# Will this change to a Trainium2 kernel pass its check?

The kernel runs 3 model parts in a row (unet, rnnt, qwen05) on the 8 cores of one Trainium2 chip. It is written with Tile and Bass and kept as a source tree under src/, which a build step joins into one file. The check builds it, runs it in the instruction-level simulator with the race detector on, and compares the outputs with a reference. The source before the change passes.

## The change

~~~diff
--- a/src/qwen05/fold.py
+++ b/src/qwen05/fold.py
@@ -4,17 +4,18 @@
 def run(k, p, h, gain=None):
     nc, pair, last = k.nc, k.arena.pairs[1], gain is None
     then = norm.Nothing() if last else norm.Beside(k, p, h, gain)
-    act, out = ({}, h.h) if last else ({"act": [h.x, h.sq, h.norm], "pool": then.pool}, h.x)
+    act = {} if last else {"act": [h.x, h.sq, h.norm], "pool": then.pool}
     with order.section(k, pe=[p.fold, *h.parts, pair], dve=[pair, h.x, *then.dve] + [h.h] * last, **act) as s:
+        ps = pair[0 : 2 * cf.ROWS, 0, 0 : cf.WIDE]
         for i in range(2):
-            for b in range(2):
-                ps, cols = pair[0 : cf.ROWS, b, 0 : cf.WIDE], slice(b * cf.WIDE, (b + 1) * cf.WIDE)
-                mm = nc.tensor.matmul(ps, lhsT=p.fold[:, i, :], rhs=h.parts[i][:, cols], start=i == 0, stop=i == 1)
-                if i:
-                    s.dve.wait(s.pe, s.pe.up(mm))
-                    s.dve.up(nc.vector.tensor_add(out[:, cols], ps, h.x[:, cols]))
-        if not last:
-            then.behind(s, norm.squares(k, s, h, (1, 2)))
+            for b, rows in norm.BOTH:
+                mm = nc.tensor.matmul(ps[rows, :], lhsT=p.fold[:, i, :], rhs=h.parts[i][:, b * cf.WIDE : (b + 1) * cf.WIDE], start=i == 0, stop=i == 1)
+        s.dve.wait(s.pe, s.pe.up(mm))
+        if last:
+            for b, rows in norm.BOTH:
+                s.dve.up(nc.vector.tensor_add(h.h[:, b * cf.WIDE : (b + 1) * cf.WIDE], ps[rows, :], h.x[rows, :]))
+        else:
+            then.behind(s, norm.squares(k, s, h, s.dve.up(nc.vector.tensor_add(h.x[:], ps, h.x[:]))))
     if not last:
         norm.send(k, h)
 
--- a/src/qwen05/layer.py
+++ b/src/qwen05/layer.py
@@ -11,7 +11,7 @@
 def run(k, p, weights, sums, during):
     a, b = p.halves
     for h in (a, b):
-        norm.run(k, p, h, 0, sums)
+        norm.first(k, p, h, sums)
     during(0, "start")
     for i, w in enumerate(weights):
         if i == 0:
--- a/src/qwen05/load.py
+++ b/src/qwen05/load.py
@@ -1,5 +1,6 @@
 from concourse import bass
 from src.common.stream import Load, whole
+from src.qwen05 import config as cf
 TILES = "(k p) c -> p k c"
 def heads(k):
     return k.pid % 7
@@ -27,6 +28,7 @@
         loads.append(Load(p.rows, p.rows[2 * i + 1 : 2 * i + 2, :], ins["b_k"][i : i + 1, :]))
         loads.append(Load(p.bv, p.bv[:, i, :], ins["b_v"][i].partition_broadcast(128)))
     for n, (name, i) in enumerate((("g_a", 0), ("g_m", 0), ("g_a", 1), ("g_m", 1))):
-        loads.append(Load(p.gains, p.gains[:, n, :], ins[name][i].partition_broadcast(32)))
+        for b in range(2):
+            loads.append(Load(p.gains, p.gains[32 * b : 32 * b + 32, n, :], ins[name][i, cf.WIDE * b : cf.WIDE * (b + 1)].partition_broadcast(32)))
     return [loads + [whole(t, ins[n][:, :].rearrange("(i p) c -> p i c", p=128)) for t, n in zip(p.angles, ("cos", "sin"))]]
 
--- a/src/qwen05/mixed.py
+++ b/src/qwen05/mixed.py
@@ -1,4 +1,3 @@
-from src.common import matmul
 from src.common import turn
 from src.qwen05 import config as cf
 from src.qwen05 import norm
@@ -8,13 +7,12 @@
     with norm.section(k, then, pe, [h.x, h.sq, h.norm], [turned, pair, h.mixt, h.x]) as s:
         s.dve.wait(s.pe, s.pe.up(turn.blocks(k, bank, [h.mixes[:, r, :] for r in range(cf.HEADS)], n)))
         s.pe.wait(s.dve, s.dve.up(nc.vector.tensor_copy(h.mixt[:].rearrange("p r t -> p (r t)"), turn.view(bank, 128, n * cf.HEADS))))
-        outs = [pair[0:n, b, 0 : cf.WIDE] for b in range(2)]
-        done = [s.pe.up(mm) for mm in matmul.wide(k, outs, w.o, h.mixt, cf.HEADS, cf.WIDE)]
-        for b in range(2):
-            cols = slice(b * cf.WIDE, (b + 1) * cf.WIDE)
-            s.dve.wait(s.pe, done[b])
-            s.dve.up(nc.vector.tensor_add(h.x[:, cols], outs[b], h.x[:, cols]))
-        then.behind(s, norm.squares(k, s, h, (2, 3)))
+        ps = pair[0 : 2 * n, 0, 0 : cf.WIDE]
+        for r in range(cf.HEADS):
+            for b, rows in norm.BOTH:
+                mm = nc.tensor.matmul(ps[rows, :], lhsT=h.mixt[:, r, :], rhs=w.o[:, r, b * cf.WIDE : (b + 1) * cf.WIDE], start=r == 0, stop=r == cf.HEADS - 1)
+        s.dve.wait(s.pe, s.pe.up(mm))
+        then.behind(s, norm.squares(k, s, h, s.dve.up(nc.vector.tensor_add(h.x[:], ps, h.x[:]))))
     if then.pool:
         norm.send(k, h)
 
--- a/src/qwen05/norm.py
+++ b/src/qwen05/norm.py
@@ -3,12 +3,10 @@
 from src.common import roots
 from src.qwen05 import config as cf
 ALU, ACTF = mybir.AluOpType, mybir.ActivationFunctionType
+BOTH = ((0, slice(0, cf.ROWS)), (1, slice(cf.ROWS, 2 * cf.ROWS)))
 def squares(k, s, h, ready):
-    for b in range(2):
-        cols = slice(b * cf.WIDE, (b + 1) * cf.WIDE)
-        s.act.wait(s.dve, ready[b])
-        n = s.act.up(k.nc.scalar.activation(out=h.sq[:, cols], in_=h.x[:, cols], func=ACTF.Square, accum_out=h.norm[:, b : b + 1]))
-    return n
+    s.act.wait(s.dve, ready)
+    return s.act.up(k.nc.scalar.activation(out=h.sq[:], in_=h.x[:], func=ACTF.Square, accum_out=h.norm[:, 0:1]))
 class Beside:
     def __init__(self, k, p, h, gain):
         self.k, self.p, self.h, self.gain = k, p, h, gain
@@ -20,13 +18,21 @@
     def step(self, s, step):
         v, h, n = self.k.nc.vector, self.h, self.h.norm
         if step == 0:
-            s.dve.wait(s.dve, s.dve.up(v.tensor_scalar(out=n[:, 2:3], in0=n[:, 0:1], scalar1=1.0 / cf.C, scalar2=cf.EPS, op0=ALU.mult, op1=ALU.add)))
-            s.pool.wait(s.dve, s.dve.up(v.tensor_scalar(out=n[:, 3:4], in0=n[:, 1:2], scalar1=1.0 / cf.C, scalar2=n[:, 2:3], op0=ALU.mult, op1=ALU.add)))
-            self.rooted = roots.inverse(self.k, s, n[:, 4:5], n[:, 3:4])
+            for b, rows in BOTH:
+                s.dve.up(v.tensor_copy(n[rows, 1:2], n[BOTH[1 - b][1], 0:1]))
+            self.root(s)
         elif step == 1:
             s.dve.wait(s.pool, self.rooted)
-            done = s.dve.up(v.scalar_tensor_tensor(out=h.h[:], in0=h.x[:], scalar=n[:, 4:5], in1=self.p.gains[:, self.gain, :], op0=ALU.mult, op1=ALU.mult))
+            for b, rows in BOTH:
+                done = s.dve.up(v.scalar_tensor_tensor(
+                    out=h.h[:, b * cf.WIDE : (b + 1) * cf.WIDE], in0=h.x[rows, :], scalar=n[rows, 4:5], in1=self.p.gains[rows, self.gain, :], op0=ALU.mult, op1=ALU.mult))
             s.finished(s.dve, done, h.h)
+    def root(self, s):
+        v, n = self.k.nc.vector, self.h.norm
+        s.dve.up(v.tensor_scalar(out=n[:, 2:3], in0=n[:, 0:1], scalar1=1.0 / cf.C, scalar2=cf.EPS, op0=ALU.mult, op1=ALU.add))
+        s.dve.own()
+        s.pool.wait(s.dve, s.dve.up(v.tensor_scalar(out=n[:, 3:4], in0=n[:, 1:2], scalar1=1.0 / cf.C, scalar2=n[:, 2:3], op0=ALU.mult, op1=ALU.add)))
+        self.rooted = roots.inverse(self.k, s, n[:, 4:5], n[:, 3:4])
 class Nothing:
     dve = pool = ()
     def step(self, s, step):
@@ -38,13 +44,13 @@
 def send(k, h):
     for i, out in enumerate(h.hrows):
         k.x.gather(out[:], h.h[16 * i : 16 * i + 16, :], "R s c -> S (R s) c")
-def run(k, p, h, gain, sums=None):
-    alone = Beside(k, p, h, gain)
-    with order.section(k, dve=alone.dve + ([sums] if sums else []), pool=alone.pool) as s:
-        if sums:
-            at = cf.ROWS * h.g
-            s.dve.wait(s.dve, s.dve.up(k.nc.vector.tensor_copy(h.norm[:, 0:2], sums[at : at + cf.ROWS, :])))
-        for step in (0, 1):
-            alone.step(s, step)
+def first(k, p, h, sums):
+    alone, at = Beside(k, p, h, 0), cf.ROWS * h.g
+    with order.section(k, dve=[*alone.dve, sums], pool=alone.pool) as s:
+        for _, rows in BOTH:
+            s.dve.up(k.nc.vector.tensor_copy(h.norm[rows, 0:2], sums[at : at + cf.ROWS, :]))
+        s.dve.own()
+        alone.root(s)
+        alone.step(s, 1)
     send(k, h)
 
--- a/src/qwen05/plan.py
+++ b/src/qwen05/plan.py
@@ -12,8 +12,8 @@
     def __init__(self, put, first, shared, slots, g):
         self.g, self.tiles = g, (2 * g, 2 * g + 1)
         name = lambda n: f"q{'ab'[g]}_{n}"
-        self.x, self.h = put(name("x"), [cf.ROWS, cf.C], F32), put(name("h"), [cf.ROWS, cf.C], BF16)
-        self.sq, self.norm = put(name("sq"), [cf.ROWS, cf.C], BF16), put(name("norm"), [cf.ROWS, 8], F32)
+        self.x, self.h = put(name("x"), [2 * cf.ROWS, cf.WIDE], F32), put(name("h"), [cf.ROWS, cf.C], BF16)
+        self.sq, self.norm = put(name("sq"), [2 * cf.ROWS, cf.WIDE], BF16), put(name("norm"), [2 * cf.ROWS, 8], F32)
         self.hrows = [first(name(f"hrows{t}"), [128, cf.C], BF16) for t in range(2)]
         self.ht = put(name("ht"), [128, 7, cf.HALF], BF16)
         self.raw = [put(name(f"raw{i}"), [128, cf.HALF], BF16) for i in range(2)]
@@ -35,7 +35,7 @@
         self.mask, self.perm = put("q_mask", [128, 128], BF16), put("q_perm", [128, 128], BF16)
         self.same, self.fold = put("q_same", [128, 16], F32), put("q_fold", [128, 2, cf.ROWS], BF16)
         self.cos, self.sin = put("q_cos", [128, cf.T], BF16), put("q_sin", [128, cf.T], BF16)
-        self.gains = put("q_gains", [cf.ROWS, 4, cf.C], BF16)
+        self.gains = put("q_gains", [2 * cf.ROWS, 4, cf.WIDE], BF16)
         self.bv = put("q_bv", [128, 2, 128], BF16)
         self.rows, self.cols = put("q_rows", [4, 128], BF16), put("q_cols", [128, 4], F32)
         put = k.arena.region("angles")
--- a/src/rnnt/down.py
+++ b/src/rnnt/down.py
@@ -22,8 +22,10 @@
         s.act.up(nc.scalar.activation(out=p.hn[:, cols], in_=p.yrows[:, cols], func=ACTF.Square, accum_out=p.sums[:, i : i + 1]))
         s.act.own()
     for x, at in zip(xs, (0, 32)):
-        s.dve.up(nc.vector.tensor_copy(x[:, 0:640], p.yrows[at : at + 32, :]))
-        s.pool.up(nc.gpsimd.tensor_copy(x[:, 640:896], p.yrows[at : at + 32, 0:256]))
+        rows = p.yrows[at : at + 32, :]
+        s.dve.up(nc.vector.tensor_copy(x[0:32, :], rows[:, 0:448]))
+        s.dve.up(nc.vector.tensor_copy(x[32:64, 0:192], rows[:, 448:640]))
+        s.pool.up(nc.gpsimd.tensor_copy(x[32:64, 192:448], rows[:, 0:256]))
 def send(k, p):
     with order.section(k, dve=[p.yrows, p.yout]) as s:
         s.dve.up(k.nc.vector.tensor_copy(p.yout[:], p.yrows[:]))
~~~

## Review

In src/qwen05/plan.py the change lays x and sq out as two 32-row halves of 448 columns and gives norm 64 rows of 8 columns. This look is to find out which files exist under src and where the arena and order helpers lie.

~~~text
$ wc -l src/*
    1 src/NAME
  206 src/build.py
   49 src/common/arena.py
   63 src/common/attend.py
    6 src/common/columns.py
   21 src/common/consts.py
   30 src/common/exchange.py
   12 src/common/fill.py
   38 src/common/groupnorm.py
   22 src/common/kernel.py
   10 src/common/matmul.py
   31 src/common/order.py
    3 src/common/roots.py
   30 src/common/stream.py
    9 src/common/turn.py
    6 src/main.py
   20 src/qwen05/columns.py
   14 src/qwen05/config.py
   12 src/qwen05/down.py
    2 src/qwen05/finish.py
   19 src/qwen05/fold.py
   24 src/qwen05/heads.py
   47 src/qwen05/layer.py
   31 src/qwen05/load.py
   19 src/qwen05/mixed.py
   49 src/qwen05/norm.py
   51 src/qwen05/plan.py
   34 src/qwen05/project.py
   39 src/qwen05/tables.py
   30 src/qwen05/up.py
   13 src/rnnt/config.py
   30 src/rnnt/down.py
   18 src/rnnt/drive.py
   12 src/rnnt/first.py
   26 src/rnnt/layer.py
   23 src/rnnt/load.py
   45 src/rnnt/lstm.py
   33 src/rnnt/plan.py
   22 src/rnnt/project.py
   33 src/rnnt/up.py
   56 src/schedule.py
   18 src/shards.py
   10 src/unet/config.py
   14 src/unet/conv.py
    6 src/unet/enter.py
   29 src/unet/heads.py
   24 src/unet/layer.py
   24 src/unet/leave.py
   26 src/unet/load.py
   47 src/unet/norms.py
   40 src/unet/plan.py
   52 src/unet/project.py
 1529 total
~~~

The listing shows src/common/order.py with 31 lines and src/common/arena.py with 49 lines. This look is to find out what section, wait, up and own do to semaphores.

~~~text
$ cat -n src/common/order.py | sed -n '1,31p'
1	from contextlib import contextmanager
2	class Line:
3	    def __init__(self, tc, engine, name):
4	        self.engine, self.sem, self.n = engine, tc.alloc_semaphore(name), 0
5	    def up(self, inst):
6	        inst.then_inc(self.sem, 1)
7	        self.n += 1
8	        return self.n
9	    def wait(self, other, n):
10	        if n > 0:
11	            self.engine.wait_ge(other.sem, n)
12	    def own(self):
13	        self.wait(self, self.n)
14	class Lines:
15	    def __init__(self, tc):
16	        nc = tc.nc
17	        self.pe, self.act, self.dve = Line(tc, nc.tensor, "pe"), Line(tc, nc.scalar, "act"), Line(tc, nc.vector, "dve")
18	        self.pool = Line(tc, nc.gpsimd, "pool")
19	        self.early = []
20	    def finished(self, line, n, *tensors):
21	        self.early.append((line, n, tensors))
22	@contextmanager
23	def section(k, **uses):
24	    done, lines = {}, k.lines
25	    lines.early = []
26	    for name in uses:
27	        getattr(lines, name).n = 0
28	    with k.tc.tile_critical(done=done):
29	        yield lines
30	        for line, n, tensors in [(getattr(lines, e), getattr(lines, e).n, t) for e, t in uses.items()] + lines.early:
31	            done.setdefault((line.sem, n), []).extend(t[:] for t in tensors)
~~~

src/common/arena.py likely places the tiles. This look is to find out how regions are sized, what shares bytes, and how the pairs banks are made.

~~~text
$ cat -n src/common/arena.py | sed -n '1,49p'
1	from concourse import mybir
2	F32, BF16 = mybir.dt.float32, mybir.dt.bfloat16
3	BYTES = {F32: 4, BF16: 2}
4	BANK = 512
5	KB = 1024
6	SIZE = 207 * KB + 512
7	REGIONS = {
8	    "consts": (0, 1.75),
9	    "tables": (1.75, 12.5),
10	    "unet weights": (12.5, 27.5),
11	    "rnnt rows": (12.5, 15.25),
12	    "qwen first": (15.25, 22.5),
13	    "rnnt weights": (27.5, 109),
14	    "unet gathers": (54, 62),
15	    "unet convs": (62, 68.5),
16	    "qwen weights 1": (27.5, 70.5),
17	    "qwen half 0": (70.75, 97.75),
18	    "qwen shared": (97.75, 109),
19	    "qwen half 1": (109, 141.5),
20	    "unet work": (109, 145.5),
21	    "rnnt work": (109, 141.5),
22	    "rnnt vectors": (145.5, 151.5),
23	    "rnnt slots": (141.5, 151.75),
24	    "unet slots": (151.75, 161.75),
25	    "qwen weights 0": (162, 205),
26	    "zeros": (162, 164),
27	    "angles": (205, 207.5),
28	    "qwen slots": (162, 190),
29	}
30	class Arena:
31	    def __init__(self, tc):
32	        self.nc = tc.nc
33	        self.slab = self.nc.alloc_sbuf_tensor("arena", [128, SIZE], mybir.dt.uint8)
34	        self.base = self.nc.sbuf_base - SIZE
35	        self.pairs = [self.nc.alloc_psum_tensor(f"banks{i}", [128, 2, BANK], F32) for i in range(4)]
36	    def banks(self, n):
37	        return self.pairs[n // 2][:, n % 2, :]
38	    def region(self, name):
39	        return Region(self, *(int(kb * KB) for kb in REGIONS[name]))
40	class Region:
41	    def __init__(self, arena, at, end):
42	        self.arena, self.at, self.end = arena, at, end
43	    def __call__(self, name, shape, dtype):
44	        size = BYTES[dtype]
45	        for n in shape[1:]:
46	            size *= n
47	        at, self.at = self.at, self.at + -(-size // 32) * 32
48	        assert at % 32 == 0 and self.at <= self.end, (name, self.at / KB, self.end / KB)
49	        return self.arena.nc.alloc_sbuf_tensor_at(name, list(shape), dtype, offset=self.arena.base + at)
~~~

The listing shows src/qwen05/plan.py with 51 lines. This look is to find out which regions hold x, h, sq, norm and gains, and what first and put mean there.

~~~text
$ cat -n src/qwen05/plan.py | sed -n '1,51p'
1	from src.common.arena import BF16, F32
2	from src.qwen05 import config as cf
3	class Weights:
4	    def __init__(self, k, i):
5	        put = k.arena.region(f"qwen weights {i}")
6	        self.layer = i
7	        self.q, self.k, self.v = (put(f"q{i}_w{n}", [128, 7, 128], BF16) for n in "qkv")
8	        self.o = put(f"q{i}_wo", [128, 7, cf.C], BF16)
9	        self.gate, self.up = put(f"q{i}_wg", [128, 7, cf.HID], BF16), put(f"q{i}_wu", [128, 7, cf.HID], BF16)
10	        self.down = put(f"q{i}_wd", [128, 5, cf.C], BF16)
11	class Half:
12	    def __init__(self, put, first, shared, slots, g):
13	        self.g, self.tiles = g, (2 * g, 2 * g + 1)
14	        name = lambda n: f"q{'ab'[g]}_{n}"
15	        self.x, self.h = put(name("x"), [cf.ROWS, cf.C], F32), put(name("h"), [cf.ROWS, cf.C], BF16)
16	        self.sq, self.norm = put(name("sq"), [cf.ROWS, cf.C], BF16), put(name("norm"), [cf.ROWS, 8], F32)
17	        self.hrows = [first(name(f"hrows{t}"), [128, cf.C], BF16) for t in range(2)]
18	        self.ht = put(name("ht"), [128, 7, cf.HALF], BF16)
19	        self.raw = [put(name(f"raw{i}"), [128, cf.HALF], BF16) for i in range(2)]
20	        self.t1 = [put(name(f"t1{i}"), [128, cf.HALF], BF16) for i in range(2)]
21	        self.t2 = [put(name(f"t2{i}"), [128, cf.HALF], BF16) for i in range(2)]
22	        self.q, self.k = put(name("q"), [128, cf.HALF], BF16), put(name("k"), [128, cf.HALF], BF16)
23	        self.v = put(name("v"), [128, 2, 128], BF16)
24	        self.soft = put(name("soft"), [128, 4, 4], F32)
25	        self.mix = [put(name(f"mix{t}"), [128, 128], BF16) for t in range(2)]
26	        self.mixes, self.mixt = shared(name("mixes"), [cf.ROWS, 8, 128], BF16), put(name("mixt"), [128, 7, cf.ROWS], BF16)
27	        self.hid = put(name("hid"), [128, 5, cf.HALF], BF16)
28	        self.part = [put(name(f"part{t}"), [128, cf.C], BF16) for t in range(2)]
29	        self.parts = [shared(name(f"parts{t}"), [128, cf.C], BF16) for t in range(2)]
30	        self.slots = slots(name("slots"), [cf.ROWS, 8, cf.C], BF16)
31	        self.shared = [*self.hrows, self.mixes, *self.parts, self.slots]
32	class Plan:
33	    def __init__(self, k):
34	        put = k.arena.region("tables")
35	        self.mask, self.perm = put("q_mask", [128, 128], BF16), put("q_perm", [128, 128], BF16)
36	        self.same, self.fold = put("q_same", [128, 16], F32), put("q_fold", [128, 2, cf.ROWS], BF16)
37	        self.cos, self.sin = put("q_cos", [128, cf.T], BF16), put("q_sin", [128, cf.T], BF16)
38	        self.gains = put("q_gains", [cf.ROWS, 4, cf.C], BF16)
39	        self.bv = put("q_bv", [128, 2, 128], BF16)
40	        self.rows, self.cols = put("q_rows", [4, 128], BF16), put("q_cols", [128, 4], F32)
41	        put = k.arena.region("angles")
42	        self.angles = [put(f"q_angle{i}", [128, 4, 32], BF16) for i in range(2)]
43	        self.angles4 = [put(f"q_angle4{i}", [128, 4, 4, 32], BF16) for i in range(2)]
44	        places = [k.arena.region(f"qwen half {g}") for g in range(2)]
45	        put = places[1]
46	        self.p = [put(f"q_p{i}", [128, 512], BF16) for i in range(2)]
47	        self.pt = [put(f"q_pt{i}", [128, 512], BF16) for i in range(2)]
48	        self.sg = [put(f"q_sg{i}", [128, cf.HALF], F32) for i in range(2)]
49	        others = [k.arena.region(f"qwen {name}") for name in ("first", "shared", "slots")]
50	        self.halves = [Half(place, *others, g) for g, place in enumerate(places)]
51	        self.shared = [t for h in self.halves for t in h.shared]
~~~

order.py declares used tiles as done at each section's end; arena.py overlays regions, with qwen half 0 at 70.75 KB inside rnnt weights; plan.py puts x first in region qwen half 0 and behind p, pt and sg in half 1. Hazards to settle: shared bytes in rows 32 to 63, lost waits, counts. What do the writers in src/rnnt/down.py declare and wait for?

~~~text
$ cat -n src/rnnt/down.py | sed -n '1,30p'
1	from concourse import mybir
2	from src.common import matmul
3	from src.common import order
4	from src.rnnt import config as cf
5	ACTF = mybir.ActivationFunctionType
6	def uses(k, p, xs):
7	    pair = k.arena.pairs[0]
8	    return dict(pe=[p.w_down, p.hid, pair], act=[p.sums, p.hn, p.yrows], dve=[pair, p.xb, p.yrows, *xs], pool=[*xs, p.yrows])
9	def emit(k, s, p, xs, hid):
10	    nc, pair = k.nc, k.arena.pairs[0]
11	    outs = [pair[0 : cf.ROWS, b, 0 : cf.HALF] for b in range(2)]
12	    for line, n in hid:
13	        s.pe.wait(line, n)
14	    done = [s.pe.up(mm) for mm in matmul.wide(k, outs, p.w_down, p.hid, cf.UP, cf.HALF)]
15	    s.dve.own()
16	    for b in range(2):
17	        s.dve.wait(s.pe, done[b])
18	        n = s.dve.up(nc.vector.tensor_add(p.yrows[:, b * cf.HALF : (b + 1) * cf.HALF], outs[b], p.xb[:, b, :]))
19	    for line in (s.act, s.dve, s.pool):
20	        line.wait(s.dve, n)
21	    for i, cols in enumerate((slice(0, 640), slice(0, 256))):
22	        s.act.up(nc.scalar.activation(out=p.hn[:, cols], in_=p.yrows[:, cols], func=ACTF.Square, accum_out=p.sums[:, i : i + 1]))
23	        s.act.own()
24	    for x, at in zip(xs, (0, 32)):
25	        s.dve.up(nc.vector.tensor_copy(x[:, 0:640], p.yrows[at : at + 32, :]))
26	        s.pool.up(nc.gpsimd.tensor_copy(x[:, 640:896], p.yrows[at : at + 32, 0:256]))
27	def send(k, p):
28	    with order.section(k, dve=[p.yrows, p.yout]) as s:
29	        s.dve.up(k.nc.vector.tensor_copy(p.yout[:], p.yrows[:]))
30	    k.x.gather(p.slots[:], p.yout[:], "R t c -> S t R c")
~~~

src/rnnt/down.py lines 24 to 26 fill x on DVE and Pool after both wait for the DVE count at line 20, and xs are declared at line 8. Hazards added: literal counts, and two 32-row matmul outputs in one bank. The overlay remains open: the rnnt work region starts at 109 KB as half 1 does. Which rnnt tiles lie under x at half 1?

~~~text
$ cat -n src/rnnt/plan.py | sed -n '1,33p'
1	from src.common.arena import BF16, F32
2	from src.rnnt.config import VECTORS
3	COUNT = sum(n for _, n in VECTORS)
4	class Plan:
5	    def __init__(self, k):
6	        put = k.arena.region("rnnt weights")
7	        self.w_in, self.w_back = put("r_win", [128, 5, 2560], BF16), put("r_wback", [128, 5, 2560], BF16)
8	        self.w_o = put("r_wo", [128, 5, 640], BF16)
9	        self.w_up, self.w_down = put("r_wup", [128, 5, 1280], BF16), put("r_wdown", [128, 10, 640], BF16)
10	        put = k.arena.region("rnnt vectors")
11	        self.rows, self.cols = put("r_rows", [COUNT, 128], BF16), put("r_cols", [128, COUNT], F32)
12	        self.bias = put("r_bias", [64, 2, 640], BF16)
13	        self.hc = [put("r_h0", [16, 640], BF16), put("r_c0", [16, 640], BF16)]
14	        put = k.arena.region("rnnt rows")
15	        self.yrows, self.yout = put("r_yrows", [64, 640], BF16), put("r_yout", [64, 640], BF16)
16	        put = k.arena.region("rnnt work")
17	        self.state0, self.cell = put("r_state0", [128, 80], BF16), put("r_cell", [128, 80], F32)
18	        self.drive = put("r_drive", [128, 4, 20, 16], F32)
19	        self.sig, self.sigo = put("r_sig", [128, 160], F32), put("r_sigo", [128, 80], F32)
20	        self.cand, self.out = put("r_cand", [128, 80], F32), put("r_out", [128, 80], F32)
21	        self.fc, self.ig = put("r_fc", [128, 80], F32), put("r_ig", [128, 80], F32)
22	        self.trail = put("r_trail", [128, 5, 64], BF16)
23	        self.xb, self.x1 = put("r_xb", [64, 2, 320], F32), put("r_x1", [64, 2, 320], F32)
24	        self.stats, self.mv, self.w = put("r_stats", [64, 2, 6], F32), put("r_mv", [64, 2], F32), put("r_w", [64, 4], F32)
25	        self.sums = put("r_sums", [64, 2], F32)
26	        self.hn, self.h = put("r_hn", [64, 640], BF16), put("r_h", [128, 5, 64], BF16)
27	        self.hid = put("r_hid", [128, 10, 64], BF16)
28	        self.slots = k.arena.region("rnnt slots")("r_slots", [64, 8, 640], BF16)
29	        self.shared = [self.slots]
30	        at, self.col = 0, {}
31	        for name, n in VECTORS:
32	            self.col[name] = self.cols[:, at : at + n]
33	            at += n
~~~

With the terms of rnnt/plan.py, half 1's x covers offsets 6144 to 7936 from 109 KB if HALF is 256 (HALF not yet read); that crosses sig to trail, whose order stays open. The matmuls to partitions 32 to 63 weigh more: the matmul wait counts the last of two column groups. What does the documentation say about the semaphore of a later matmul proving the earlier one complete?

~~~text
$ grep -rnE '(column|col)[ -]?(tile|group|strip)s?.*(semaphore|complet|finish|order|before)|[Mm]atmul.*(finish|complete)s?.*(order|earlier|before)|WrongResult|race detector.*(matmul|Tensor|PSUM)' docs
(library or docs, not printed)
~~~

02-psum.md line 212, on nop, holds the one hit on what orders a matmul and its reader. What does docs/trainium-docs/memories/02-psum.md say near it about matmuls to two quadrants of one bank?

~~~text
$ cat -n docs/trainium-docs/memories/02-psum.md | sed -n '150,225p'
(library or docs, not printed)
~~~

02-psum.md line 156 says that accumulation groups which share a bank but lie in separate quadrants do not depend on each other. What does 01-tensor-engine.md say of tiles and semaphores?

~~~text
$ grep -rnE 'program order|different tiles|race detector|detector|column tile|col(umn)? (strip|group)|tile_position=' docs/trainium-docs/engines/01-tensor-engine.md
(library or docs, not printed)
~~~

01-tensor-engine.md line 432 says that the start partition of the output slice is the column tile; line 406 says, from timing alone and with starts not read, that a single increment, put on the final matmul, came after all of them where matmuls of unequal length ran on different tiles. The order before x is written over rnnt tiles is the other open hazard. In src/rnnt/layer.py, does the mlp run as one section, and what precedes down.emit, whose writes touch sig to trail?

~~~text
$ cat -n src/rnnt/layer.py | sed -n '1,26p'
1	from src.common import fill
2	from src.common import order
3	from src.rnnt import config as cf
4	from src.rnnt import down
5	from src.rnnt import drive
6	from src.rnnt import first
7	from src.rnnt import lstm
8	from src.rnnt import project
9	from src.rnnt import up
10	def steps(k, p, y, yrows, during):
11	    first.run(k, p, yrows)
12	    drive.run(k, p, y)
13	    during("drive")
14	    lstm.run(k, p)
15	    during("steps")
16	def mlp(k, p, halves):
17	    xs, parts = [h.x for h in halves], {}
18	    for uses in (project.uses(k, p), up.uses(k, p), down.uses(k, p, xs), dict(pe=[p.w_in])):
19	        for line, tensors in uses.items():
20	            parts[line] = parts.get(line, []) + tensors
21	    with order.section(k, **parts) as s:
22	        project.emit(k, s, p)
23	        fill.emit(k, k.arena.banks(6), p.w_in, cf.FILL)
24	        down.emit(k, s, p, xs, up.emit(k, s, p))
25	def send(k, p):
26	    down.send(k, p)
~~~

rnnt/layer.py lines 17 to 24 show one section holding project, up and down, with the x tiles of both halves passed to down.uses. Does Tile order critical sections by overlapping addresses, so that retired rnnt tiles under x count too?

~~~text
$ grep -rnE '(overlap|alias|address).*(tile_critical|tensor|alloc_sbuf_tensor_at|depend|byte)|alloc_sbuf_tensor_at|done=' docs/trainium-docs/programming-models/02-tile.md
(library or docs, not printed)
~~~

02-tile.md line 154 answers the alias question for sections with done=: at the borders of a section's body and everywhere outside bodies, Tile orders accesses to tensors that share bytes and were placed by alloc_sbuf_tensor_at with differing names, unless the kernel built its own SBTensorHandle for one. The offset of x in half 1 still rests on HALF. Which values do HALF, C and HEADS have in src/qwen05/config.py?

~~~text
$ cat -n src/qwen05/config.py | sed -n '1,14p'
1	T = 512
2	C = 896
3	KT = 7
4	HALF = 256
5	ROWS = 32
6	WIDE = 448
7	HEAD = 64
8	HEADS = 7
9	HID = 608
10	HT = ((0, 128), (128, 128), (256, 128), (384, 128), (512, 96))
11	EPS = 1e-6
12	FILL = 20
13	STEP_FILL = 2
14	MASKED = -(2.0**100)
~~~

config.py gives HALF 256, C 896, HEADS 7; HALF 256 fixes x of half 1 at 6144. Does the changed kernel pass the check?

## Verdict

1. The change stores x, sq and gains as two 32-row halves of 448 columns, gives norm 64 rows of 8 columns, and sums both halves in one PSUM bank.
2. Bytes: half 1's x lies at 6144 to 7936 from 109 KB, on trail (7840 to 8480) among others. In the mlp section (rnnt/layer.py 18-24) Pool and DVE write x after waiting for the final add (down.py 19-20), which follows PE's down matmuls; these follow project. Across these sections, which pass done=, Tile orders such tiles at the borders of a body and outside bodies: they share bytes, alloc_sbuf_tensor_at placed them with differing names, and arena.py builds no SBTensorHandle of its own (02-tile.md 154).
3. PSUM: the two interleaved groups lie in separate quadrants, so neither disturbs the other (02-psum.md 156). The start partition of the output slice is the column tile (01-tensor-engine.md 432); in timings alone, with starts not read, a single increment on the final matmul came after all of them where matmuls of unequal length ran on different tiles (406). Here DVE waits for the increment on the final matmul.
4. DVE: copies into norm column 1 are followed by own (order.py 12-13) before the second tensor_scalar reads columns 1 and 2. In first, own precedes root. Multiplies wait for Pool.
5. Counts: literals in squares are gone.
6. Values: both sums add up in either half; columns 448 to 640 and 0 to 256 match.
7. Still open: the library's own operand checks and late readers of unet work tiles were not read. Likely harmless; passes.

Forecast: passes.

## The check

~~~text
tile_stack_unet_rnnt_qwen05.py: 50 modules, 1383 lines
Relative error of output 0 in the simulator: 2.676e-03
Relative error of output 1 in the simulator: 3.648e-03
Relative error of output 2 in the simulator: 4.124e-03
1 passed
~~~

## What the pass rests on

The check passed with relative errors of 2.676e-03, 3.648e-03 and 4.124e-03. The own wait in root stands between the cross-half copies and the second tensor_scalar. What are the exact lines of root now in src/qwen05/norm.py, so that this wait alone can be taken away?

~~~text
$ cat -n src/qwen05/norm.py | sed -n '1,56p'
1	from concourse import mybir
2	from src.common import order
3	from src.common import roots
4	from src.qwen05 import config as cf
5	ALU, ACTF = mybir.AluOpType, mybir.ActivationFunctionType
6	BOTH = ((0, slice(0, cf.ROWS)), (1, slice(cf.ROWS, 2 * cf.ROWS)))
7	def squares(k, s, h, ready):
8	    s.act.wait(s.dve, ready)
9	    return s.act.up(k.nc.scalar.activation(out=h.sq[:], in_=h.x[:], func=ACTF.Square, accum_out=h.norm[:, 0:1]))
10	class Beside:
11	    def __init__(self, k, p, h, gain):
12	        self.k, self.p, self.h, self.gain = k, p, h, gain
13	        self.act, self.dve, self.pool = [], [h.x, h.norm, p.gains], [h.norm, k.c.neg_half]
14	    def behind(self, s, squared):
15	        s.dve.wait(s.act, squared)
16	        for step in (0, 1):
17	            self.step(s, step)
18	    def step(self, s, step):
19	        v, h, n = self.k.nc.vector, self.h, self.h.norm
20	        if step == 0:
21	            for b, rows in BOTH:
22	                s.dve.up(v.tensor_copy(n[rows, 1:2], n[BOTH[1 - b][1], 0:1]))
23	            self.root(s)
24	        elif step == 1:
25	            s.dve.wait(s.pool, self.rooted)
26	            for b, rows in BOTH:
27	                done = s.dve.up(v.scalar_tensor_tensor(
28	                    out=h.h[:, b * cf.WIDE : (b + 1) * cf.WIDE], in0=h.x[rows, :], scalar=n[rows, 4:5], in1=self.p.gains[rows, self.gain, :], op0=ALU.mult, op1=ALU.mult))
29	            s.finished(s.dve, done, h.h)
30	    def root(self, s):
31	        v, n = self.k.nc.vector, self.h.norm
32	        s.dve.up(v.tensor_scalar(out=n[:, 2:3], in0=n[:, 0:1], scalar1=1.0 / cf.C, scalar2=cf.EPS, op0=ALU.mult, op1=ALU.add))
33	        s.dve.own()
34	        s.pool.wait(s.dve, s.dve.up(v.tensor_scalar(out=n[:, 3:4], in0=n[:, 1:2], scalar1=1.0 / cf.C, scalar2=n[:, 2:3], op0=ALU.mult, op1=ALU.add)))
35	        self.rooted = roots.inverse(self.k, s, n[:, 4:5], n[:, 3:4])
36	class Nothing:
37	    dve = pool = ()
38	    def step(self, s, step):
39	        pass
40	    behind = step
41	def section(k, other, pe, act, dve):
42	    pool = {"pool": other.pool} if other.pool else {}
43	    return order.section(k, pe=pe, act=act, dve=[*dve, *other.dve], **pool)
44	def send(k, h):
45	    for i, out in enumerate(h.hrows):
46	        k.x.gather(out[:], h.h[16 * i : 16 * i + 16, :], "R s c -> S (R s) c")
47	def first(k, p, h, sums):
48	    alone, at = Beside(k, p, h, 0), cf.ROWS * h.g
49	    with order.section(k, dve=[*alone.dve, sums], pool=alone.pool) as s:
50	        for _, rows in BOTH:
51	            s.dve.up(k.nc.vector.tensor_copy(h.norm[rows, 0:2], sums[at : at + cf.ROWS, :]))
52	        s.dve.own()
53	        alone.root(s)
54	        alone.step(s, 1)
55	    send(k, h)
~~~

norm.py line 33 is the own wait of root; lines 21 and 22 copy the other half's sums into column 1, and line 34 reads columns 1 and 2. order.py line 13 makes own wait for DVE's whole count. Does the check report a race when this wait alone is removed?

The own wait in root of src/qwen05/norm.py, line 33, orders DVE's second tensor_scalar behind the first, whose column 2 it takes as a pointer scalar, and behind the two copies of step 0 that bring the other half's sums into column 1. Without the wait the race detector should report a data race on the norm tile, first in the section of norm.first.

~~~diff
--- a/src/qwen05/norm.py
+++ b/src/qwen05/norm.py
@@ -30,7 +30,6 @@
     def root(self, s):
         v, n = self.k.nc.vector, self.h.norm
         s.dve.up(v.tensor_scalar(out=n[:, 2:3], in0=n[:, 0:1], scalar1=1.0 / cf.C, scalar2=cf.EPS, op0=ALU.mult, op1=ALU.add))
-        s.dve.own()
         s.pool.wait(s.dve, s.dve.up(v.tensor_scalar(out=n[:, 3:4], in0=n[:, 1:2], scalar1=1.0 / cf.C, scalar2=n[:, 2:3], op0=ALU.mult, op1=ALU.add)))
         self.rooted = roots.inverse(self.k, s, n[:, 4:5], n[:, 3:4])
 class Nothing:
~~~

The report should be a data race: a RaceCondition from the race detector on qa_norm, between DVE's first tensor_scalar writing column 2 and DVE's second tensor_scalar reading it, in the section of norm.first for half a.

~~~text
tile_stack_unet_rnnt_qwen05.py: 50 modules, 1382 lines
E   concourse.bass_interp.WorkerRaceCondition: Worker process crashed during simulation: 1 (exit code 1), 2 (exit code 1), 3 (exit code 1), 6 (exit code 1), 7 (exit code 1), 8 (exit code 1)
E   Worker 1 raised bass_rust.RaceCondition: Single-core race (core 0)
E   READ(timed_kernel/qa_norm_221) without proper synchronization with prior op WRITE(timed_kernel/qa_norm_221) which is DVE instruction #123, but this READ is only synchronized with DVE instructions through #122.
E   Prior Instruction I-1895 : DVE TensorScalarPtr wait:S[dve]>=120 out=[dt.float32@timed_kernel/qa_norm_221_set+2:[[8, 64], [1, 1]]] in=[dt.float32@timed_kernel/qa_norm_221_set:[[8, 64], [1, 1]], 0.0011160714285714285, 0.000001] op0=AluOpType.mult reverse0=False op1=AluOpType.add reverse1=False apply_transpose=False is_tensor_scalar_addr=False is_scalar_tensor_tensor=False is_tensor_tensor_scan=False negate_second_output=False  update:S[dve]++1 layer=timed_kernel
E   Current Instruction I-1896 : DVE TensorScalarPtr out=[dt.float32@timed_kernel/qa_norm_221_set+3:[[8, 64], [1, 1]]] in=[dt.float32@timed_kernel/qa_norm_221_set+1:[[8, 64], [1, 1]], 0.0011160714285714285, dt.float32@timed_kernel/qa_norm_221_set+2:[[8, 64], [1, 1]]] op0=AluOpType.mult reverse0=False op1=AluOpType.add reverse1=False apply_transpose=False is_tensor_scalar_addr=False is_scalar_tensor_tensor=False is_tensor_tensor_scan=False negate_second_output=False  update:S[dve]++1 layer=timed_kernel
E   Prior WRITE AP: PhysicalAccessPattern(ap=[[8, 64], [1, 1]], offset=2, dtype=dt.float32, dynamic_ap_info=None, memref='timed_kernel/qa_norm_221', memsetref='timed_kernel/qa_norm_221_set', shape_register=None, bass_ap=None)
E   Current READ AP: PhysicalAccessPattern(ap=[[8, 64], [1, 1]], offset=2, dtype=dt.float32, dynamic_ap_info=None, memref='timed_kernel/qa_norm_221', memsetref='timed_kernel/qa_norm_221_set', shape_register=None, bass_ap=None)
E   Shadow view of prior WRITE:1344
E   Shadow view of current READ:1344
E   Prior Instruction Traceback:
E     File "test_sim_stack_unet_rnnt_qwen05.py", line 1161, in test_tile_stack_unet_rnnt_qwen05
E       _rtest()
E     File "test_sim_stack_unet_rnnt_qwen05.py", line 867, in test_tile_stack_unet_rnnt_qwen05
E       _ret = tile_stack_unet_rnnt_qwen05_kernel(tc, ins, outs)
E     File "src/main.py:6, in tile_stack_unet_rnnt_qwen05_kernel
E       schedule__run(tc, ins, outs)
E     File "src/schedule.py:54, in schedule__run
E       qwen05_layer__run(k, q, w, r.sums, in_qwen)
E     File "src/qwen05/layer.py:14, in qwen05_layer__run
E       qwen05_norm__first(k, p, h, sums)
E     File "src/qwen05/norm.py:52, in qwen05_norm__first
E       alone.root(s)
E     File "src/qwen05/norm.py:32, in root
E       s.dve.up(v.tensor_scalar(out=n[:, 2:3], in0=n[:, 0:1], scalar1=1.0 / qwen05_config__C, scalar2=qwen05_config__EPS, op0=qwen05_norm__ALU.mult, op1=qwen05_norm__ALU.add))
E   Current Instruction Traceback:
E     File "test_sim_stack_unet_rnnt_qwen05.py", line 1161, in test_tile_stack_unet_rnnt_qwen05
E       _rtest()
E     File "test_sim_stack_unet_rnnt_qwen05.py", line 867, in test_tile_stack_unet_rnnt_qwen05
E       _ret = tile_stack_unet_rnnt_qwen05_kernel(tc, ins, outs)
E     File "src/main.py:6, in tile_stack_unet_rnnt_qwen05_kernel
E       schedule__run(tc, ins, outs)
E     File "src/schedule.py:54, in schedule__run
E       qwen05_layer__run(k, q, w, r.sums, in_qwen)
E     File "src/qwen05/layer.py:14, in qwen05_layer__run
E       qwen05_norm__first(k, p, h, sums)
E     File "src/qwen05/norm.py:52, in qwen05_norm__first
E       alone.root(s)
E     File "src/qwen05/norm.py:33, in root
E       s.pool.wait(s.dve, s.dve.up(v.tensor_scalar(out=n[:, 3:4], in0=n[:, 1:2], scalar1=1.0 / qwen05_config__C, scalar2=n[:, 2:3], op0=qwen05_norm__ALU.mult, op1=qwen05_norm__ALU.add)))
E   caused by RuntimeError: in instruction I-1896: OpDebugInfo(OpDebugInfoData { op_name: None, tensorizer_id: None, filename: Some("tile_stack_unet_rnnt_qwen05.py"), lineno: Some(302), bass_funcname: Some("qwen05_norm__Beside.root"), kernel_name: Some("test_tile_stack_unet_rnnt_qwen05:timed_kernel"), 
E   (The other workers' errors are in this exception's `raised`, and on stderr.)
1 failed
~~~

## Why

In src/qwen05/norm.py, root issues two DVE tensor_scalar instructions on the norm tile: line 32 writes column 2, and line 34 takes it as scalar2. Between them, line 33 makes DVE wait for its own count on the semaphore dve. The changed kernel passed with this wait; with it alone removed, worker 1 raised RaceCondition on qa_norm, in the section of norm.first, for that write and that read. The runs do not isolate the copies of step 0 into column 1, the single matmul wait in mixed.py and fold.py, or the placement of x over rnnt tiles.

In these runs, the check passed where DVE waited for the count of the column 2 write before the instruction that reads it, and failed where that read followed with no wait between.

Read before the verdict: src/common/order.py:1-31, src/common/arena.py:1-49, src/qwen05/plan.py:1-51, src/rnnt/down.py:1-30, src/rnnt/plan.py:1-33, docs/trainium-docs/memories/02-psum.md:150-225, src/rnnt/layer.py:1-26, src/qwen05/config.py:1-14.
